# Will this change to a Trainium2 kernel pass its check?

The kernel runs 3 model parts in a row (ast, sdxl, stablelm) on the 8 cores of one Trainium2 chip. It is written with Tile and Bass and kept as a source tree under src/, which a build step joins into one file. The check builds it, runs it in the instruction-level simulator with the race detector on, and compares the outputs with a reference. The source before the change passes.

## The change

~~~diff
--- a/src/ast/attention.py
+++ b/src/ast/attention.py
@@ -13,11 +13,11 @@
     kqv(k, p, Split(f"ast{i}", HEADS, CHUNKS, BANKS, START, q_on_act=True, bias=lambda b: cols.by_layer("b_kq", i, b), warm=(2, 1)[i]), hooks)
 def out(k, p, i, filler, meanwhile=None):
     nc = k.nc
-    k.loaded(f"b_o{i}", nc.vector)
+    k.loaded(f"b_o{i}", nc.tensor)
     tally, mark = p.x_mark
     tally.wait(nc.vector, mark)
     bias, banks = p.wide_of("b_o", i), k.arena.banks[4:6]
-    seeds = [seed(k, bank, n, (0, p.x[:, at : at + n], bias[:, at : at + n])) for (_, _, at, n), bank in zip(PIECES, banks)]
+    seeds = [seed(k, bank, bias[:, at : at + n], (0, p.x[:, at : at + n])) for (_, _, at, n), bank in zip(PIECES, banks)]
     k.stream.ahead = 4
     k.stream.window(19, (k.pe, k.pe.at))
     filler()
--- a/src/ast/layer.py
+++ b/src/ast/layer.py
@@ -41,7 +41,7 @@
         if i == 0:
             mlp(k, p, i, False, warm, clear_rest)
         else:
-            mlp(k, p, i, True, warm, between={OWN_BLOCKS - 1: lambda: [stage() for stage in stages[3:]]})
+            mlp(k, p, i, True, warm, lambda: memory.send(k, sdxl), between={OWN_BLOCKS - 1: lambda: [stage() for stage in stages[3:]]})
 def gather(k, p, y0_all):
     tally, mark = p.x_mark
     tally.wait(k.nc.gpsimd, mark)
--- a/src/ast/plan.py
+++ b/src/ast/plan.py
@@ -60,7 +60,7 @@
         self.x_in = a.put("x_in", [OWN, WIDTH], BF16, SHARED + SHARED_PLAN["PT1"][0])
         self.x = a.kept("x", [OWN, WIDTH], F32, tag="ast_x")
         self.y0 = a.put("ast_y0", [OWN, WIDTH], BF16, KEPT + KEPT_PLAN["x"][0] + 3072)
-        self.wide = a.kept("wide", [OWN, 2 * len(WIDE_KEYS), WIDTH], BF16, tag="ast_wide")
+        self.wide = a.kept("wide", [1, 2 * len(WIDE_KEYS), WIDTH], BF16, tag="ast_wide")
         self.hTq = self.hT_all = a.shared("ast_hT", [P, DIE, CHUNKS, OWN], BF16)
         self.h_flat = a.shared("h_flat", [P, CHUNKS, UNIT], BF16, tag="ast_h_flat")
         self.Q = a.shared("Q", [P, 5 * UNIT], BF16)
@@ -78,12 +78,11 @@
         self.sums_in = a.shared("ast_sums", [P, CHUNKS, OWN], BF16)
         self.got = {}
         self.early, self.cols = Early(k), columns(k)
-    def wide_of(self, key, layer, cols=WIDTH):
-        return self.wide[:, WIDE_KEYS.index(key) * 2 + layer, :cols]
+    def wide_of(self, key, layer):
+        return self.wide[:, WIDE_KEYS.index(key) * 2 + layer, :]
     def load_wide(self, k, i, keys=WIDE_KEYS):
         for key in keys:
-            src = k.ins[f"ast_{key}"][i, :]
-            k.side(f"{key}{i}", self.wide_of(key, i, src.shape[0]), src.partition_broadcast(OWN))
+            k.side(f"{key}{i}", self.wide_of(key, i), k.ins[f"ast_{key}"][i : i + 1, :])
     def items(self, k, memory):
         first = [Side("x", lambda: k.side("x", self.x_in[:], k.ins["ast_x"][:, :]), 1536)]
         w = weights(k)
--- a/src/common/arena.py
+++ b/src/common/arena.py
@@ -28,8 +28,9 @@
     idle=(33024, 1024),
     lm_shift=(34048, 32),
     token=(34112, 64),
+    ones=(34176, 192),
 )
-KEPT_BYTES = 34176
+KEPT_BYTES = 34368
 SHARED = KEPT + KEPT_BYTES
 SHARED_PLAN = dict(
     Q=(0, 3840),
--- a/src/common/core.py
+++ b/src/common/core.py
@@ -1,5 +1,5 @@
 from src.common.arena import Arena
-from src.common.dims import BF16, P
+from src.common.dims import BF16, OWN, P
 from src.common.exchange import Exchange
 from src.common.stream import Stream
 from src.common.tally import Tally
@@ -15,10 +15,12 @@
         self.ident = self.arena.kept("ident", [P, P], BF16)
         self.idle = self.arena.kept("idle", [P, 512], BF16)
         self.token = self.arena.kept("token", [32, 4], BF16)
+        self.ones = self.arena.kept("ones", [1, OWN], BF16)
         self.stream = Stream(self)
         self.exchange = Exchange(self)
     def start_warm(self):
         self.dve.tick(self.nc.vector.memset(self.idle[:], 0.0))
+        self.dve.tick(self.nc.vector.memset(self.ones[:], 1.0))
         self.idle_mark = self.dve.at
     def warm(self, n, bank, cols=512):
         nc = self.nc
--- a/src/common/mlp.py
+++ b/src/common/mlp.py
@@ -32,10 +32,10 @@
     for _, name in c.groups[1:]:
         p.got[name] = ex.got(name)
 def seeds(k, p, c, pieces, banks):
-    k.loaded(c.wide[0], k.nc.vector)
+    k.loaded(c.wide[0], k.nc.tensor)
     tally, mark = p.x_mark
     tally.wait(k.nc.vector, mark)
-    return [seed(k, bank, n, (0, p.x[:, at : at + n], c.wide[1][:, at : at + n])) for (_, _, at, n), bank in zip(pieces, banks)]
+    return [seed(k, bank, c.wide[1][:, at : at + n], (0, p.x[:, at : at + n])) for (_, _, at, n), bank in zip(pieces, banks)]
 def weights(k, c, name, m, j):
     entry, chunk, block = c.entry(name, m, j)
     return k.stream.use(entry)[:, chunk, block * P : (block + 1) * P]
--- a/src/common/residual.py
+++ b/src/common/residual.py
@@ -1,13 +1,14 @@
-from src.common.dims import ALU, F32, OWN, P
+from src.common.dims import ALU, F32, OWN
 from src.common.norm import measure
-def seed(k, bank, cols, *sources):
+def seed(k, bank, bias, *sources):
     nc = k.nc
     k.dve.wait(nc.tensor, k.idle_mark)
     bank.claim(nc.tensor)
-    m = k.pe.tick(nc.tensor.matmul(bank.ap[:, :cols], lhsT=k.idle[:, :P], rhs=k.idle[:, :cols], start=True, stop=True))
+    m = k.pe.tick(nc.tensor.matmul(bank.ap[:OWN, : bias.shape[-1]], lhsT=k.ones[:], rhs=bias, start=True, stop=True))
     k.pe.wait(nc.vector, m)
-    for at, x, bias in sources:
-        k.dve.tick(nc.vector.tensor_tensor(bank.ap[:OWN, at : at + x.shape[-1]], x, bias, op=ALU.add))
+    for at, x in sources:
+        out = bank.ap[:OWN, at : at + x.shape[-1]]
+        k.dve.tick(nc.vector.tensor_tensor(out, out, x, op=ALU.add))
     return k.dve.at
 def accumulate(k, bank, cols, terms):
     for lhsT, rhs in terms:
--- a/src/sdxl/cross_attention.py
+++ b/src/sdxl/cross_attention.py
@@ -138,9 +138,10 @@
     divided.append(values(k, p, 1, done[1]))
     turn(k, p, 0, divided[0])
     divided.append(values(k, p, 2, done[2]))
-    k.loaded("sdxl_b_co", nc.vector)
+    k.loaded("sdxl_b_co", nc.tensor)
     bias, banks = p.wide_of("b_co"), k.arena.banks[0:4]
-    start = lambda n: seed(k, banks[n], PIECES[n][3], (0, *(t[:, PIECES[n][2] : PIECES[n][2] + PIECES[n][3]] for t in (p.x, bias))))
+    cols = [slice(at, at + n) for _, _, at, n in PIECES]
+    start = lambda n: seed(k, banks[n], bias[:, cols[n]], (0, p.x[:, cols[n]]))
     seeds = [start(0)]
     turn(k, p, 1, divided[1])
     seeds += [start(1), start(2)]
--- a/src/sdxl/layer.py
+++ b/src/sdxl/layer.py
@@ -8,7 +8,7 @@
 def attention(k, p, y0, x_mark, gather):
     p.x_mark = x_mark
     qkv(k, p, y0)
-    attend(k, p, HEADS, windows=(13, 13), after_v=lambda: (gather(), memory.send(k, p)), gelu=False)
+    attend(k, p, HEADS, windows=(26, 13), after_v=gather, gelu=False)
 def rest(k, p, y0, after_share, steps, meanwhile):
     p.load_wide(k, ("b_co", "b_down"))
     memory.clear_q2(k, p)
--- a/src/sdxl/plan.py
+++ b/src/sdxl/plan.py
@@ -30,8 +30,8 @@
         self.cols = self.columns(k)
         self.x = a.kept("x", [OWN, WIDTH], F32, tag="sdxl_x")
         self.y1 = a.kept("x", [OWN, WIDTH], BF16, tag="sdxl_y1")
-        self.wide = a.kept("wide", [OWN, len(WIDE_KEYS) - 1, WIDTH], BF16, tag="sdxl_wide")
-        self.b_down = a.kept("b_down", [OWN, WIDTH], BF16)
+        self.wide = a.kept("wide", [1, len(WIDE_KEYS) - 1, WIDTH], BF16, tag="sdxl_wide")
+        self.b_down = a.kept("b_down", [1, WIDTH], BF16)
         self.hTq, self.h_pair_read = a.shared("sdxl_hTq", [P, DIE, CHUNKS, OWN], BF16), None
         self.h_flat = a.shared("h_flat", [P, CHUNKS, UNIT], BF16, tag="sdxl_h_flat")
         self.Q, self.K, self.V, self.PT, self.mixn, self.mix_in = ast.Q, ast.K, ast.V, ast.PT, ast.mixn, ast.mix_in
@@ -69,5 +69,5 @@
     def load_wide(self, k, keys):
         k.dve.wait(k.nc.sync, k.dve.at)
         for key in keys:
-            k.side(f"sdxl_{key}", self.wide_of(key), k.ins[f"sdxl_{key}"][:].partition_broadcast(OWN))
+            k.side(f"sdxl_{key}", self.wide_of(key), k.ins[f"sdxl_{key}"][:].rearrange("(o n) -> o n", o=1))
 
--- a/src/sdxl/self_attention.py
+++ b/src/sdxl/self_attention.py
@@ -23,14 +23,14 @@
 def out(k, p, y0):
     nc, ex = k.nc, k.exchange
     bias, banks = p.wide_of("b_o"), k.arena.banks[0:4]
-    k.loaded("sdxl_b_o", nc.vector)
+    k.loaded("sdxl_b_o", nc.tensor)
     tally, mark = p.x_mark
     tally.wait(nc.vector, mark)
     def sources(at, cols):
         for a, z in ((at, min(at + cols, WRAP)), (max(at, WRAP), at + cols)):
             if a < z:
-                yield a - at, y0[:, a % WRAP : a % WRAP + z - a], bias[:, a:z]
-    seeds = [seed(k, bank, cols, *sources(at, cols)) for (_, _, at, cols), bank in zip(PIECES, banks)]
+                yield a - at, y0[:, a % WRAP : a % WRAP + z - a]
+    seeds = [seed(k, bank, bias[:, at : at + cols], *sources(at, cols)) for (_, _, at, cols), bank in zip(PIECES, banks)]
     k.stream.ahead = 5
     k.stream.window(52, (k.pe, k.pe.at))
     ex.sent("y0").wait(nc.scalar, ex.sent("y0").at)
~~~

## Review

The change moves biases from broadcast rows to a one-row tile, seeded by a matmul with ones, and moves memory.send. Which files make up src/?

~~~text
$ wc -l src/*
     1 src/NAME
    24 src/ast/attention.py
    13 src/ast/config.py
    49 src/ast/layer.py
    83 src/ast/mlp.py
    91 src/ast/plan.py
   206 src/build.py
   111 src/common/arena.py
   304 src/common/attend.py
    14 src/common/chip.py
    69 src/common/consts.py
    39 src/common/core.py
    16 src/common/dims.py
    84 src/common/exchange.py
    58 src/common/heads.py
   112 src/common/mlp.py
    87 src/common/norm.py
   135 src/common/qkv.py
    59 src/common/residual.py
    26 src/common/section.py
   102 src/common/stream.py
    26 src/common/tally.py
    36 src/main.py
    72 src/schedule.py
    14 src/sdxl/config.py
   150 src/sdxl/cross_attention.py
    22 src/sdxl/layer.py
    88 src/sdxl/memory.py
   100 src/sdxl/mlp.py
    72 src/sdxl/plan.py
    37 src/sdxl/self_attention.py
   136 src/stablelm/attention.py
    16 src/stablelm/config.py
    98 src/stablelm/heads.py
    42 src/stablelm/inputs.py
    63 src/stablelm/layer.py
    68 src/stablelm/output.py
   109 src/stablelm/plan.py
    49 src/stablelm/weights.py
  2881 total
~~~

The listing shows 39 files, with the memory layout likely in src/common/arena.py. Where do the new ones tile and SHARED lie?

~~~text
$ cat -n src/common/arena.py | sed -n '1,80p'
1	from src.common.dims import BANK, BF16, F32, P
2	from src.common.tally import Slot
3	RING = 91 * 1024
4	KEPT = RING
5	KEPT_PLAN = dict(
6	    ident=(0, 256),
7	    cols=(256, 1024),
8	    wide=(1280, 9216),
9	    x=(10496, 5120),
10	    memT=(15616, 4096),
11	    b_down=(15616, 2560),
12	    xn=(20736, 2560),
13	    hT=(23296, 1920),
14	    mix_in=(25216, 1920),
15	    stats=(27136, 192),
16	    small=(27328, 64),
17	    nm2=(27392, 64),
18	    nmb=(27456, 64),
19	    recs=(27520, 64),
20	    onehot=(27584, 1024),
21	    nmc=(28608, 64),
22	    nmcT=(28672, 1152),
23	    kvc=(29824, 832),
24	    lm_tables=(30656, 512),
25	    lm_cos=(31168, 384),
26	    lm_sin=(31840, 384),
27	    lm_masks=(32512, 512),
28	    idle=(33024, 1024),
29	    lm_shift=(34048, 32),
30	    token=(34112, 64),
31	)
32	KEPT_BYTES = 34176
33	SHARED = KEPT + KEPT_BYTES
34	SHARED_PLAN = dict(
35	    Q=(0, 3840),
36	    K=(3840, 7680),
37	    V=(11520, 3968),
38	    PT0=(15488, 4608),
39	    PT1=(20096, 4608),
40	    mixT=(24704, 2304),
41	    mixn0=(27008, 384),
42	    mixn1=(27392, 384),
43	    ast_hT=(49920, 4608),
44	    h_flat=(39680, 7680),
45	    sdxl_hTq=(54528, 7680),
46	    scratch=(30336, 2304),
47	    KTc=(33280, 2560),
48	    Vs=(27776, 2560),
49	    Vc=(35840, 3840),
50	    mem=(57600, 4096),
51	    q2=(7680, 3840),
52	    PTc=(39680, 3840),
53	    mix_tok=(27904, 2560),
54	    hT_all=(49920, 7680),
55	    sdxl_part=(21760, 7680),
56	    ast_hid=(39680, 4608),
57	    ast_part=(44288, 1536),
58	    ast_sums=(62208, 1536),
59	    sums_in=(39680, 10240),
60	    hid=(57600, 7680),
61	    act0=(65280, 768),
62	    act1=(66048, 768),
63	    lm_hT=(0, 3840),
64	    lm_xres=(3840, 2048),
65	    lm_K=(5888, 3072),
66	    lm_V=(8960, 2112),
67	    lm_K_far=(11520, 3072),
68	    lm_V_far=(14592, 2112),
69	    lm_Q=(16704, 3072),
70	    lm_wv=(29440, 10240),
71	    lm_cos0=(39680, 384),
72	    lm_cos1=(40064, 384),
73	    lm_sin0=(40448, 384),
74	    lm_sin1=(40832, 384),
75	    lm_PT0=(42752, 1344),
76	    lm_PT1=(44096, 1344),
77	    lm_mixT=(45440, 1536),
78	    lm_y=(46976, 2048),
79	    lm_mix_all=(49920, 6144),
80	    lm_vT=(60672, 1536),
~~~

The diff places ones at 34176, directly under SHARED, so SHARED moves up 192 bytes. Open hazards: dropped vector waits, moved send. How does the core set up its tiles, its start memsets and idle_mark?

~~~text
$ cat -n src/common/core.py | sed -n '1,39p'
1	from src.common.arena import Arena
2	from src.common.dims import BF16, P
3	from src.common.exchange import Exchange
4	from src.common.stream import Stream
5	from src.common.tally import Tally
6	class Core:
7	    def __init__(self, tc, ins, outs):
8	        self.tc, self.nc, self.ins, self.outs = tc, tc.nc, ins, outs
9	        self.pe = Tally(tc, "pe_done")
10	        self.act = Tally(tc, "act_done")
11	        self.dve = Tally(tc, "dve_done")
12	        self.pool = Tally(tc, "pool_done")
13	        self.loads = {}
14	        self.arena = Arena(tc.nc)
15	        self.ident = self.arena.kept("ident", [P, P], BF16)
16	        self.idle = self.arena.kept("idle", [P, 512], BF16)
17	        self.token = self.arena.kept("token", [32, 4], BF16)
18	        self.stream = Stream(self)
19	        self.exchange = Exchange(self)
20	    def start_warm(self):
21	        self.dve.tick(self.nc.vector.memset(self.idle[:], 0.0))
22	        self.idle_mark = self.dve.at
23	    def warm(self, n, bank, cols=512):
24	        nc = self.nc
25	        if not n:
26	            return
27	        self.dve.wait(nc.tensor, self.idle_mark)
28	        bank.claim(nc.tensor)
29	        for _ in range(n):
30	            nc.tensor.matmul(bank.ap[:, :cols], lhsT=self.idle[:, :P], rhs=self.idle[:, :cols], start=True, stop=True)
31	    def side(self, name, out, in_, queue=None):
32	        if name not in self.loads:
33	            self.loads[name] = Tally(self.tc, f"load_{name}")
34	        self.loads[name].tick((queue or self.nc.sync).dma_start(out=out, in_=in_), 16)
35	    def loaded(self, name, *engines):
36	        tally = self.loads[name]
37	        for eng in engines:
38	            tally.wait(eng, tally.at)
39	        return tally, tally.at
~~~

Core lines 20 to 22 tick the idle memset on vector and idle_mark follows the ticks. Which waits does memory.send use, and where does memT get written?

~~~text
$ cat -n src/sdxl/memory.py | sed -n '1,80p'
1	from src.common.dims import BF16, HEAD, P
2	from src.sdxl.config import MEM, MEM_CHUNKS, OWN_KV
3	def constants(k, p):
4	    nc = k.nc
5	    def pool(emit):
6	        k.pool.wait(nc.gpsimd, k.pool.at)
7	        k.pool.tick(emit())
8	    pool(lambda: nc.gpsimd.memset(p.Vc[:, :, HEAD], 1.0))
9	    pool(lambda: nc.gpsimd.memset(p.nmcT[:], 0.0))
10	    pool(lambda: nc.gpsimd.tensor_copy(p.onehot[:], k.ident[:, 0:4].unsqueeze(2).to_broadcast([P, 4, P])))
11	def clear_q2(k, p):
12	    nc = k.nc
13	    k.pe.wait(nc.gpsimd, k.pe.at)
14	    for side, rows in ((0, slice(HEAD, P)), (1, slice(0, HEAD))):
15	        k.pool.wait(nc.gpsimd, k.pool.at)
16	        k.pool.tick(nc.gpsimd.memset(p.q2[rows, :, side, :], 0.0))
17	def turn(k, p):
18	    nc, banks = k.nc, k.arena.banks
19	    k.loaded("mem", nc.tensor)
20	    for h in range(2):
21	        bank = banks[6 + h]
22	        bank.claim(nc.tensor)
23	        out = bank.ap.bitcast(BF16)
24	        for j in range(8):
25	            c = 8 * h + j
26	            ins = nc.tensor.transpose(out[:, j * P : (j + 1) * P], p.mem[:, c::MEM_CHUNKS], k.ident[:])
27	        k.pe.wait(nc.scalar, k.pe.tick(ins))
28	        dst = p.memT[:, 8 * h : 8 * h + 8, :]
29	        k.act.tick(nc.scalar.copy(dst, out.rearrange("p (c m) -> p c m", c=8)))
30	        bank.give(k.act)
31	    p.memT_mark = k.act.at
32	def make(k, p, stages):
33	    stages[0]()
34	    keys(k, p)
35	    stages[1]()
36	    values(k, p)
37	    stages[2]()
38	def keys(k, p):
39	    nc, bank = k.nc, k.arena.banks[0]
40	    w = k.stream.use("sdxl_ck")
41	    k.act.wait(nc.tensor, p.memT_mark)
42	    bank.claim(nc.tensor)
43	    for rows, col in ((P, 0), (OWN_KV - P, P)):
44	        for c in range(MEM_CHUNKS):
45	            ins = nc.tensor.matmul(
46	                bank.ap[:rows, col : col + MEM], lhsT=w[:, c, col : col + rows], rhs=p.memT[:, c, :], start=c == 0, stop=c == MEM_CHUNKS - 1
47	            )
48	    m = k.pe.tick(ins)
49	    k.stream.release("sdxl_ck", m)
50	    k.pe.wait(nc.scalar, m)
51	    k.act.tick(nc.scalar.copy(p.k_own[:, 0, :], bank.ap[:, :MEM]))
52	    k.act.tick(nc.scalar.copy(p.k_own[: OWN_KV - P, 1, :], bank.ap[: OWN_KV - P, MEM : 2 * MEM]))
53	    bank.give(k.act)
54	def values(k, p):
55	    nc, bank = k.nc, k.arena.banks[1]
56	    w = k.stream.use("sdxl_cv")
57	    bank.claim(nc.tensor)
58	    for c in range(MEM_CHUNKS):
59	        ins = nc.tensor.matmul(bank.ap[:, :OWN_KV], lhsT=p.memT[:, c, :], rhs=w[:, c, :], start=c == 0, stop=c == MEM_CHUNKS - 1)
60	    m = k.pe.tick(ins)
61	    k.stream.release("sdxl_cv", m)
62	    k.pe.wait(nc.scalar, m)
63	    k.act.tick(nc.scalar.copy(p.v_own[:], bank.ap[:, :OWN_KV]))
64	    bank.give(k.act)
65	    p.v_own_mark = k.act.at
66	def send(k, p):
67	    k.act.wait(k.nc.gpsimd, p.v_own_mark)
68	    k.exchange.send("memory", lambda me, to: key_moves(p, me) + value_moves(p, me))
69	    p.got["memory"] = k.exchange.got("memory")
70	def cuts(start, count, *steps):
71	    edges = {0, count}
72	    for origin, step in steps:
73	        edges |= {e for e in range(1, count) if (start + e - origin) % step == 0}
74	    edges = sorted(edges)
75	    return [(a, b - a) for a, b in zip(edges, edges[1:])]
76	def key_moves(p, me):
77	    out, first = [], OWN_KV * me
78	    for s, n in cuts(first, OWN_KV, (0, P), (first, P)):
79	        g = first + s
80	        out.append((p.k_own[s % P : s % P + n, s // P, :], p.KTc[g % P : g % P + n, g // P, :]))
~~~

The send is moved by the change in two layer files. In which order do the stages of ast run, and where are stages handed over in src/ast/layer.py?

~~~text
$ cat -n src/ast/layer.py | sed -n '1,49p'
1	from src.ast.attention import out, qkv
2	from src.ast.config import HEADS, LAYERS, OWN_BLOCKS, WIDTH
3	from src.ast.mlp import mlp
4	from src.common.attend import attend
5	from src.common.consts import clear_qk, ones_row
6	from src.common.dims import HEAD, OWN
7	from src.common.norm import measure
8	from src.sdxl import memory
9	def run(k, p, warm, constants, more_loads, stages, sdxl):
10	    nc = k.nc
11	    clear_qk(k, p.Q, p.K, p.V, slice(0, HEADS.units))
12	    loaded = k.loaded("x", nc.vector)
13	    for a in (0, 384):
14	        measure(k, p.x_in[:, a : a + 384], *loaded)
15	    k.warm(8, k.arena.banks[5])
16	    def first_steps():
17	        p.ones = ones_row(k, p.K, slice(0, HEADS.units))
18	        constants()
19	        p.x_mark = k.dve, k.dve.tick(nc.vector.tensor_copy(p.x[:, :WIDTH], p.x_in[:]))
20	    def clear_rest():
21	        rest = slice(HEADS.units, 5)
22	        clear_qk(k, p.Q, p.K, p.V, rest)
23	        ones_row(k, p.K, rest)
24	    for i in range(LAYERS):
25	        x = p.x_in if i == 0 else p.x
26	        if i == 0:
27	            qkv(k, p, i, x, lambda: (warm(5), p.early.turn(k.arena.banks[0])), dict(pair_a=first_steps, die_a=lambda: p.cols.turn(k.arena.banks[7])))
28	        else:
29	            qkv(k, p, i, x, warm, dict(pair_a=lambda: memory.turn(k, sdxl)))
30	            tally, mark = k.exchange.left("die_b")
31	            tally.wait(nc.sync, mark)
32	            more_loads()
33	        v_bias = lambda u, i=i: p.cols.by_layer("b_v", i, u)[:HEAD]
34	        attend(k, p, HEADS, windows=(22, 0), v_bias=v_bias)
35	        if i == 0:
36	            out(k, p, i, lambda: k.warm(4, k.arena.banks[3]), lambda: k.warm(2, k.arena.banks[3]))
37	        else:
38	            out(k, p, i, lambda: memory.make(k, sdxl, stages[:3]))
39	        if i == 1:
40	            sdxl.load_wide(k, ("b_o",))
41	        if i == 0:
42	            mlp(k, p, i, False, warm, clear_rest)
43	        else:
44	            mlp(k, p, i, True, warm, between={OWN_BLOCKS - 1: lambda: [stage() for stage in stages[3:]]})
45	def gather(k, p, y0_all):
46	    tally, mark = p.x_mark
47	    tally.wait(k.nc.gpsimd, mark)
48	    k.exchange.send("y0", lambda me, to: [(p.y0[:, :], y0_all[me * OWN : (me + 1) * OWN, :])] if to == 0 else [])
49	    k.exchange.got("y0")
~~~

What does the mlp of ast do with its positional arguments after warm, and when does it call the one that the change now fills with memory.send?

~~~text
$ cat -n src/ast/mlp.py | sed -n '1,80p'
1	from src.ast.config import CHUNKS, DOWN, EPS, NORM_BANKS, OWN_BLOCKS, PIECES, UP
2	from src.common.dims import OWN, P
3	from src.common.mlp import Mlp, Norm, hid_ready, hidden, seeds, share
4	from src.common.residual import accumulate, settle
5	SDXL_WRAP = 512
6	GROUPS = (((0,), None), ((1,), "pair"))
7	ENTRIES = OWN_BLOCKS // DOWN
8	def mlp(k, p, i, last, filler, after_share=None, between={}):
9	    cols = p.cols
10	    norm = Norm(EPS, lambda c: cols.get(("g_m", i), c), lambda c: cols.get(("b_m", i), c), NORM_BANKS, GROUPS)
11	    c = Mlp(
12	        f"ast{i}",
13	        CHUNKS,
14	        OWN_BLOCKS,
15	        gated=False,
16	        bias=lambda name, m: cols.get(("b_up", i), m),
17	        wide=(f"b_down{i}", p.wide_of("b_down", i)),
18	        norm=norm,
19	        entry=lambda name, m, j: (f"ast{i}_up{j // UP}", j % UP, m),
20	        done=lambda name, m: [f"ast{i}_up{n}" for n in range(CHUNKS // UP) if m == OWN_BLOCKS - 1],
21	        windows={6: (21, 29)[i]},
22	    )
23	    share(k, p, norm, p.x, filler)
24	    if after_share:
25	        after_share()
26	    hidden(k, p, c, between)
27	    marks = sibling(k, p, i, lambda: seeds(k, p, c, PIECES, k.arena.banks[4:6]))
28	    own(k, p, i, marks, p.y0 if last else p.x, cuts=(SDXL_WRAP,) if last else ())
29	def terms(k, p, i, slot, at, cols, entry):
30	    for n in range(DOWN):
31	        m = DOWN * entry + n
32	        hid_ready(k, p, m)
33	        yield p.hid[:, m, slot * OWN : (slot + 1) * OWN], k.stream.use(f"ast{i}_down{entry}")[:, n, at : at + cols]
34	def sibling(k, p, i, seeds):
35	    nc, ex, banks = k.nc, k.exchange, k.arena.banks[0:2]
36	    engines = ((nc.vector, k.dve), (nc.scalar, k.act))
37	    for bank, (eng, _) in zip(banks, engines):
38	        ex.sent("sum").wait(eng, ex.sent("sum").at)
39	        bank.claim(nc.tensor)
40	    for entry in range(ENTRIES):
41	        for half, bank in enumerate(banks):
42	            for j in range(CHUNKS // 2):
43	                col = (CHUNKS // 2 * half + j) * P
44	                out = bank.ap[:, j * OWN : (j + 1) * OWN]
45	                for n in range(DOWN):
46	                    m = DOWN * entry + n
47	                    hid_ready(k, p, m)
48	                    w = k.stream.use(f"ast{i}_down{entry}")[:, n, col : col + P]
49	                    ins = nc.tensor.matmul(
50	                        out, lhsT=w, rhs=p.hid[:, m, OWN : 2 * OWN], start=(entry, j, n) == (0, 0, 0), stop=m == OWN_BLOCKS - 1, skip_group_check=True
51	                    )
52	            if (entry, half) == (0, 1):
53	                marks = seeds()
54	            if entry == ENTRIES - 1:
55	                eng, tally = engines[half]
56	                k.pe.wait(eng, k.pe.tick(ins))
57	                dst = p.part[:, CHUNKS // 2 * half : CHUNKS // 2 * (half + 1), :].rearrange("p c n -> p (c n)")
58	                src = bank.ap[:, : CHUNKS // 2 * OWN]
59	                tally.tick(nc.vector.tensor_copy(dst, src) if eng is nc.vector else nc.scalar.copy(dst, src))
60	                bank.give(tally)
61	    for _, tally in engines:
62	        tally.wait(nc.gpsimd, tally.at)
63	    flat = lambda t: t.rearrange("p c n -> p (c n)")
64	    ex.send("sum", lambda me, to: [(flat(p.part[:]), flat(p.sums_in[:]))], distances=(1,))
65	    k.stream.window((11, 13)[i], (k.dve, k.dve.at), (k.act, k.act.at))
66	    return marks
67	def own(k, p, i, seeds, x, cuts):
68	    nc, banks = k.nc, k.arena.banks[4:6]
69	    for (_, _, at, cols), bank, mark in zip(PIECES, banks, seeds):
70	        k.dve.wait(nc.tensor, mark)
71	        for entry in range(ENTRIES):
72	            ins = accumulate(k, bank, cols, terms(k, p, i, 0, at, cols, entry))
73	    k.pe.tick(ins)
74	    for entry in range(ENTRIES):
75	        k.stream.release(f"ast{i}_down{entry}")
76	    tally, mark = k.exchange.got("sum")
77	    tally.wait(nc.tensor, mark)
78	    for (_, _, at, cols), bank in zip(PIECES, banks):
79	        for c in range(at // P, (at + cols) // P):
80	            out = bank.ap[:OWN, c * P - at : (c + 1) * P - at]
~~~

The plan of sdxl places wide and b_down. Which tiles does it create, and what do load_wide and wide_of do there?

~~~text
$ cat -n src/sdxl/plan.py | sed -n '1,72p'
1	from src.common.arena import KEPT, KEPT_PLAN, SHARED, SHARED_PLAN
2	from src.common.consts import Columns
3	from src.common.dims import BF16, DIE, F32, HEAD, OWN, P, UNIT
4	from src.common.heads import HeadRows
5	from src.common.stream import Entry, Grouped, Side, rows
6	from src.common.tally import Slot
7	from src.sdxl.config import CHUNKS, HEADS, MEM, MEM_CHUNKS, OWN_BLOCKS, OWN_KV, WIDTH
8	COLUMN_KEYS = ("g_a", "b_a", "g_c", "b_c", "g_m", "b_m", "b_gate", "b_up")
9	WIDE_KEYS = ("b_o", "b_co", "b_down")
10	def halves(k, key):
11	    w = k.ins[f"sdxl_w_{key}"]
12	    return [Entry(f"sdxl_{key}{i}", CHUNKS, rows(w, 0, CHUNKS, 640 * i, 640)) for i in range(2)]
13	def memory_weights(k):
14	    return [Entry(f"sdxl_{key}", MEM_CHUNKS, Grouped(k.ins[f"sdxl_w_{key}"], MEM_CHUNKS)) for key in ("ck", "cv")]
15	def weights(k):
16	    k_q_v = [rows(k.ins[f"sdxl_w_{key}"], 0, CHUNKS) for key in "kqv"]
17	    out = [Entry("sdxl_kq", CHUNKS, *k_q_v[:2]), Entry("sdxl_v", CHUNKS, k_q_v[2])]
18	    out += [Entry(f"sdxl_o{i}", CHUNKS, HeadRows(k.ins["sdxl_w_o"], HEADS, 640 * i, 640)) for i in range(2)]
19	    for key in ("cq", "co"):
20	        out += halves(k, key)
21	    for i in range(2):
22	        for key in ("gate", "up"):
23	            out.append(Entry(f"sdxl_{key}{i}", CHUNKS, rows(k.ins[f"sdxl_w_{key}"], 0, CHUNKS, 640 * i, 640)))
24	    out += [Entry(f"sdxl_down{i}", 5, rows(k.ins["sdxl_w_down"], 5 * i, 5)) for i in range(2)]
25	    return out
26	class Plan:
27	    def __init__(self, k, ast):
28	        a = k.arena
29	        self.got = ast.got
30	        self.cols = self.columns(k)
31	        self.x = a.kept("x", [OWN, WIDTH], F32, tag="sdxl_x")
32	        self.y1 = a.kept("x", [OWN, WIDTH], BF16, tag="sdxl_y1")
33	        self.wide = a.kept("wide", [OWN, len(WIDE_KEYS) - 1, WIDTH], BF16, tag="sdxl_wide")
34	        self.b_down = a.kept("b_down", [OWN, WIDTH], BF16)
35	        self.hTq, self.h_pair_read = a.shared("sdxl_hTq", [P, DIE, CHUNKS, OWN], BF16), None
36	        self.h_flat = a.shared("h_flat", [P, CHUNKS, UNIT], BF16, tag="sdxl_h_flat")
37	        self.Q, self.K, self.V, self.PT, self.mixn, self.mix_in = ast.Q, ast.K, ast.V, ast.PT, ast.mixn, ast.mix_in
38	        self.maxima = ast.maxima
39	        self.mixT = a.shared("mixT", [P, 3 * UNIT], BF16, tag="sdxl_mixT")
40	        self.mem = a.shared("mem", [MEM, MEM_CHUNKS * P], BF16)
41	        self.memT = a.kept("memT", [P, MEM_CHUNKS, MEM], BF16)
42	        self.k_own = a.kept("kvc", [P, 2, MEM], BF16, tag="k_own")
43	        self.v_own = a.put("v_own", [MEM, OWN_KV], BF16, KEPT + KEPT_PLAN["kvc"][0] + 512)
44	        self.KTc = a.shared("KTc", [P, CHUNKS, MEM], BF16)
45	        self.Vs = a.shared("Vs", [MEM, WIDTH], BF16)
46	        self.Vc = a.shared("Vc", [MEM, 2 * CHUNKS, HEAD + 2], BF16)
47	        self.onehot = a.kept("onehot", [P, 4, P], BF16)
48	        self.q2 = a.shared("q2", [P, CHUNKS, 2, OWN], BF16)
49	        self.nmc = a.kept("nmc", [OWN, 2 * CHUNKS], BF16)
50	        self.nmcT = a.kept("nmcT", [P, 3, 2 * OWN], BF16)
51	        self.PTc = a.shared("PTc", [P, 2 * CHUNKS, OWN], BF16)
52	        self.mix_tok = a.shared("mix_tok", [OWN, 2 * CHUNKS, HEAD], BF16)
53	        self.rec = a.kept("stats", [OWN, 2 * CHUNKS], F32, tag="sdxl_rec")
54	        self.hT_all = a.shared("hT_all", [P, 4, CHUNKS, OWN], BF16)
55	        self.acts = [Slot(a.shared(f"act{i}", [P, UNIT], BF16)[:]) for i in range(2)]
56	        self.hid = a.shared("hid", [P, OWN_BLOCKS, 4 * OWN], BF16)
57	        self.part = a.shared("sdxl_part", [P, 3, WIDTH], BF16)
58	        self.sums_in = a.shared("sums_in", [OWN, 4, WIDTH], BF16)
59	    def wide_of(self, key):
60	        return self.b_down[:] if key == "b_down" else self.wide[:, WIDE_KEYS.index(key), :]
61	    def columns(self, k):
62	        parts = [(key, k.ins[f"sdxl_{key}"][:]) for key in COLUMN_KEYS]
63	        return Columns(k, "sdxl", KEPT + KEPT_PLAN["cols"][0] + 480, parts, SHARED + SHARED_PLAN["scratch"][0] + 512)
64	    def memory_items(self, k):
65	        return [
66	            Side("mem", lambda: k.side("mem", self.mem[:], k.ins["sdxl_mem"][:, :]), 4096),
67	            *memory_weights(k),
68	        ]
69	    def load_wide(self, k, keys):
70	        k.dve.wait(k.nc.sync, k.dve.at)
71	        for key in keys:
72	            k.side(f"sdxl_{key}", self.wide_of(key), k.ins[f"sdxl_{key}"][:].partition_broadcast(OWN))
~~~

The send moves from sdxl attention to ast layer 1 right after share. It lands in KTc and Vs of all cores, at 33280 and 27776. Which ast tiles occupy these bytes?

~~~text
$ cat -n src/ast/plan.py | sed -n '1,80p'
1	from src.ast.config import CHUNKS, DOWN, HEADS, LAYERS, OWN_BLOCKS, UP, WIDTH
2	from src.common.heads import HeadRows, V_COLS
3	from src.common.arena import KEPT, KEPT_PLAN, SHARED, SHARED_PLAN
4	from src.common.consts import Columns
5	from src.common.dims import BF16, DIE, F32, HEAD, OWN, P, UNIT
6	from src.common.stream import Entry, Grouped, Side, rows
7	from src.common.tally import Slot
8	EARLY_KEYS = ("g_a", "b_a")
9	GROUP = 3
10	COLUMN_KEYS = ("g_m", "b_m", "b_up")
11	WIDE_KEYS = ("b_o", "b_down")
12	OWN_HEADS = HEADS.units * HEAD
13	class Early:
14	    def __init__(self, k):
15	        self.k, n = k, len(EARLY_KEYS) * LAYERS * CHUNKS // GROUP
16	        self.rows = k.arena.put("ast_early_rows", [n, GROUP * P], BF16, SHARED + SHARED_PLAN["PT0"][0])
17	        self.cols = k.arena.put("ast_early_cols", [P, GROUP, n], F32, KEPT + KEPT_PLAN["cols"][0])
18	    def load(self, queue):
19	        for i, key in enumerate(EARLY_KEYS):
20	            src = self.k.ins[f"ast_{key}"].rearrange("l (g x) -> (l g) x", x=GROUP * P)
21	            n = src.shape[0]
22	            self.k.side("early", self.rows[n * i : n * (i + 1), :], src, queue)
23	    def turn(self, bank):
24	        k, nc, n = self.k, self.k.nc, self.rows.shape[0]
25	        k.loaded("early", nc.tensor)
26	        k.pool.wait(nc.tensor, k.ident_mark)
27	        bank.claim(nc.tensor)
28	        out = bank.ap.bitcast(BF16)[:, : GROUP * n]
29	        for c in range(GROUP):
30	            ins = nc.tensor.transpose(out[:, c * n : (c + 1) * n], self.rows[:, c::GROUP], k.ident[:n, :n])
31	        k.pe.wait(nc.vector, k.pe.tick(ins))
32	        m = k.dve.tick(nc.vector.tensor_copy(self.cols[:].rearrange("p c n -> p (c n)"), out))
33	        bank.give(k.dve)
34	        for eng in (nc.vector, nc.scalar):
35	            k.dve.wait(eng, m)
36	    def get(self, key, layer, chunk):
37	        g, c = divmod(chunk, GROUP)
38	        n = CHUNKS // GROUP
39	        at = (EARLY_KEYS.index(key) * LAYERS + layer) * n + g
40	        return self.cols[:, c, at : at + 1]
41	def columns(k):
42	    parts = [(key, k.ins[f"ast_{key}"].rearrange("l n -> (l n)")) for key in COLUMN_KEYS]
43	    b_k, b_q, b_v = (k.ins[f"ast_b_{key}"] for key in "kqv")
44	    parts.append(("b_kq", [(0, 0, b_k[:, 0:P]), (2, 0, b_k[:, P:]), (2, HEAD, b_q[:, :HEAD]), (4, 0, b_q[:, HEAD:])]))
45	    parts.append(("b_v", [(0, 0, b_v[:, 0:P]), (2, 0, b_v[:, HEAD:]), (4, 0, b_v[:, P:]), (4, HEAD, b_v[:, :HEAD])]))
46	    return Columns(k, "ast", KEPT + KEPT_PLAN["cols"][0] + 96, parts, SHARED + SHARED_PLAN["scratch"][0] + 256)
47	def weights(k):
48	    out = []
49	    for i in range(LAYERS):
50	        of = lambda key: k.ins[f"ast_w_{key}"][i]
51	        out.append(Entry(f"ast{i}_kq", CHUNKS, Grouped(of("k"), GROUP), Grouped(of("q"), GROUP)))
52	        out.append(Entry(f"ast{i}_v", CHUNKS, Grouped(of("v"), GROUP)))
53	        out.append(Entry(f"ast{i}_o", CHUNKS, HeadRows(of("o"), HEADS)))
54	        out += [Entry(f"ast{i}_up{n}", UP, rows(of("up"), UP * n, UP)) for n in range(CHUNKS // UP)]
55	        out += [Entry(f"ast{i}_down{n}", DOWN, rows(of("down"), DOWN * n, DOWN)) for n in range(OWN_BLOCKS // DOWN)]
56	    return out
57	class Plan:
58	    def __init__(self, k):
59	        a = k.arena
60	        self.x_in = a.put("x_in", [OWN, WIDTH], BF16, SHARED + SHARED_PLAN["PT1"][0])
61	        self.x = a.kept("x", [OWN, WIDTH], F32, tag="ast_x")
62	        self.y0 = a.put("ast_y0", [OWN, WIDTH], BF16, KEPT + KEPT_PLAN["x"][0] + 3072)
63	        self.wide = a.kept("wide", [OWN, 2 * len(WIDE_KEYS), WIDTH], BF16, tag="ast_wide")
64	        self.hTq = self.hT_all = a.shared("ast_hT", [P, DIE, CHUNKS, OWN], BF16)
65	        self.h_flat = a.shared("h_flat", [P, CHUNKS, UNIT], BF16, tag="ast_h_flat")
66	        self.Q = a.shared("Q", [P, 5 * UNIT], BF16)
67	        self.K = a.shared("K", [P, 2, 5, UNIT], BF16)
68	        self.V = a.shared("V", [P, 2, 3, 5, V_COLS], BF16)
69	        self.mixT = a.shared("mixT", [P, 2 * UNIT], BF16, tag="ast_mixT")
70	        self.mix_in = a.kept("mix_in", [P, 10, OWN], BF16)
71	        self.maxima = (a.kept("nm2", [P, 2, 3, 2], F32), a.kept("nmb", [P, 2, 4], BF16), a.kept("recs", [P, 2, 4], F32))
72	        self.mixn = [Slot(a.shared(f"mixn{i}", [P, 3, HEAD], BF16)[:]) for i in range(2)]
73	        self.PT = [Slot(a.shared(f"PT{i}", [P, 6, UNIT], BF16)[:]) for i in range(2)]
74	        self.h_pair_read = None
75	        self.hid = a.shared("ast_hid", [P, OWN_BLOCKS, 2 * OWN], BF16)
76	        self.acts = None
77	        self.part = a.shared("ast_part", [P, CHUNKS, OWN], BF16)
78	        self.sums_in = a.shared("ast_sums", [P, CHUNKS, OWN], BF16)
79	        self.got = {}
80	        self.early, self.cols = Early(k), columns(k)
~~~

No ast tile was printed inside 27776 to 30336 or 33280 to 35840. Where are memory arrivals, past and drain waited on, and who uses k.ones or idle_mark?

~~~text
$ grep -rnE '"memory"|"past"|drain\(|past\(|k\.ones|idle_mark|sbuf_base' src
src/sdxl/mlp.py:17:        lands_on=("k0", "k", "v", *HEADS.arrivals(), "memory", "past"),
src/sdxl/mlp.py:31:    tally, mark = p.got["past"]
src/sdxl/memory.py:68:    k.exchange.send("memory", lambda me, to: key_moves(p, me) + value_moves(p, me))
src/sdxl/memory.py:69:    p.got["memory"] = k.exchange.got("memory")
src/sdxl/memory.py:85:    tally, mark = p.got["memory"]
src/schedule.py:39:        a.got["past"] = k.exchange.past()
src/schedule.py:62:        k.exchange.drain()
src/common/arena.py:90:        self.start = nc.sbuf_base - TOTAL if nc.sbuf_base >= TOTAL else 0
src/common/core.py:22:        self.idle_mark = self.dve.at
src/common/core.py:27:        self.dve.wait(nc.tensor, self.idle_mark)
src/common/mlp.py:26:        ex.drain(*c.lands_on)
src/common/exchange.py:63:    def past(self):
src/common/exchange.py:64:        k, n = self.k, self.sent("past").at // ENGINES
src/common/exchange.py:65:        k.dve.wait(self.nc.gpsimd, k.idle_mark)
src/common/exchange.py:66:        self.send("past", lambda me, to: [(k.idle[:32, 0:1], k.token[:, n : n + 1])], distances=(DIE,))
src/common/exchange.py:67:        return self.got("past")
src/common/exchange.py:68:    def drain(self, *names):
src/common/attend.py:13:        ex.drain("k0", "k", "v")
src/common/attend.py:21:            p.got["past"] = ex.past()
src/common/qkv.py:44:            tally, mark = p.got["past"]
src/common/residual.py:5:    k.dve.wait(nc.tensor, k.idle_mark)
src/stablelm/layer.py:40:    ex.drain()
~~~

Which scratch tiles does src/stablelm/plan.py place, and do they meet Vs or KTc?

~~~text
$ cat -n src/stablelm/plan.py | sed -n '30,109p'
30	        self.masks = a.kept("lm_masks", [P, 2, P], BF16)
31	        self.hT = a.kept("hT", [P, XN_CHUNKS, OWN], BF16, tag="lm_hT_own")
32	        self.shift, self.bias = a.kept("lm_shift", [P, CHUNKS], BF16), a.kept("nmcT", [P, 3 * PAIRS], F32, tag="lm_bias")
33	        self.bias_marks, self.times = {}, {}
34	        self.wv = a.shared("lm_wv", [P, XN_CHUNKS, OWN_COLS], BF16)
35	        self.wk, self.wk_last = a.kept("wide", [P, XN_CHUNKS - 1, OWN_COLS], BF16, tag="lm_wk"), a.kept("onehot", [P, OWN_COLS], BF16, tag="lm_wk9")
36	        self.hT_all = a.shared("lm_hT", [P, DIE, XN_CHUNKS, OWN], BF16)
37	        self.xres = a.shared("lm_xres", [P, 2, OWN_COLS], BF16)
38	        self.mix_all = a.shared("lm_mix_all", [P, DIE, PAIRS, LOCAL], BF16)
39	        self.K_far, self.V_far = a.shared("lm_K_far", [P, HEADS, LOCAL], BF16), a.shared("lm_V_far", [P, 2, HEADS, HEAD + 2], BF16)
40	        self.K, self.Q = (a.shared(n, [P, HEADS, LOCAL], BF16) for n in ("lm_K", "lm_Q"))
41	        self.V = a.shared("lm_V", [P, 2, HEADS, HEAD + 2], BF16)
42	        self.turns = [(a.shared(f"lm_cos{i}", [P, LOCAL], BF16, tag=f"lm_raw_cos{i}"), a.shared(f"lm_sin{i}", [P, LOCAL], BF16, tag=f"lm_raw_sin{i}")) for i in range(2)]
43	        self.vT = a.shared("lm_vT", [P, PAIRS, LOCAL], BF16)
44	        self.mix = a.shared("lm_mix", [P, 2, HEADS, HEAD], BF16)
45	        self.PT = [Slot(a.shared(f"lm_PT{i}", [P, 7 * PART], BF16)[:]) for i in range(2)]
46	        self.mixT = a.shared("lm_mixT", [P, PAIRS, LOCAL], BF16)
47	        self.x_odd = a.shared("lm_x_odd", [OWN, Y_WIDTH], BF16)
48	        self.y = a.shared("lm_y", [P, 2, OWN_COLS], BF16)
49	        self.nmb, self.recs = a.kept("nmb", [P, HEADS, 2], BF16, tag="lm_nmb"), sdxl.maxima[2]
50	        self.rows = [k.nc.dram_tensor(f"y2_{t}", [n, cols], BF16) for t, (_, n, cols) in enumerate(OUT)]
51	        scratch = SHARED + SHARED_PLAN["scratch"][0] + 1024
52	        self.angles = a.put("lm_angles", [P, 2, 3, ROTARY], BF16, scratch)
53	        self.anglesT = a.put("lm_anglesT", [32, 2, POSITIONS], BF16, scratch + 192)
54	    def columns(self, k):
55	        parts = [(key, k.ins[f"stablelm_{key}"][:]) for key in COLUMN_KEYS]
56	        return Columns(k, "lm", KEPT + KEPT_PLAN["cols"][0] + 832, parts, SHARED + SHARED_PLAN["scratch"][0] + 768)
57	    def load_angles(self, k, queue):
58	        for i, key in enumerate(("cos", "sin")):
59	            src = k.ins[f"stablelm_{key}"]
60	            k.side("lm_angles", self.angles[:, i, 0:2, :], src[0 : 2 * P, :].rearrange("(c p) f -> p c f", p=P), queue)
61	            k.side("lm_angles", self.angles[: POSITIONS - 2 * P, i, 2, :], src[2 * P :, :], queue)
62	    def load_table(self, k):
63	        table = k.nc.inline_tensor(tables(), name="lm_table")
64	        k.loads["lm_table"] = Tally(k.tc, "load_lm_table")
65	        k.loads["lm_table"].tick(k.nc.gpsimd.dma_start(out=self.tables[:], in_=table[:]), 16)
66	def constants(k, p, bank_a, bank_b):
67	    nc, pool = k.nc, nc_pool(k)
68	    def columns():
69	        p.cols.turn(bank_b)
70	        first = p.cols.first["b_a"]
71	        p.shift_mark = k.dve.tick(nc.vector.tensor_copy(p.shift[:], p.cols.cols[:, first : first + CHUNKS]))
72	        for t, value in ((p.cos, 0.0), (p.sin, 0.0), (p.anglesT, 1.0)):
73	            k.dve.tick(nc.vector.memset(t[:], value))
74	        k.dve.wait(nc.vector, k.dve.at)
75	        pool(lambda: nc.gpsimd.memset(p.masks[:], 0.0))
76	        for i, sign in ((0, 1), (1, -1)):
77	            pool(
78	                lambda: nc.gpsimd.affine_select(
79	                    out=p.masks[:, i], in_=p.masks[:, i], pattern=[[-sign, P]], compare_op=ALU.is_ge, fill=NEVER, base=0, channel_multiplier=sign
80	                )
81	            )
82	    def turn(i):
83	        k.loaded("lm_angles", nc.tensor)
84	        bank_a.claim(nc.tensor)
85	        out = bank_a.ap.bitcast(BF16)
86	        for c in range(3):
87	            n = min(P, POSITIONS - c * P)
88	            ins = nc.tensor.transpose(out[:ROTARY, c * P : c * P + n], p.angles[:n, i, c, :], k.ident[:n, :n])
89	        k.pe.wait(nc.vector, k.pe.tick(ins))
90	        p.turned_mark = k.dve.tick(nc.vector.tensor_copy(p.anglesT[:ROTARY, i, :], out[:ROTARY, :POSITIONS]))
91	        bank_a.give(k.dve)
92	    def spread(i):
93	        k.loaded("lm_table", nc.tensor)
94	        k.dve.wait(nc.tensor, p.turned_mark)
95	        bank_b.claim(nc.tensor)
96	        ins = nc.tensor.matmul(bank_b.ap[:, :POSITIONS], lhsT=p.tables[:32, P:], rhs=p.anglesT[:, i, :], start=True, stop=True)
97	        k.pe.wait(nc.vector, k.pe.tick(ins))
98	        for arm in nc.vector.switch_core_id(n=ARMS):
99	            first = LOCAL * (rank_of(arm) // DIE)
100	            n = min(LOCAL, POSITIONS - first)
101	            nc.vector.tensor_copy((p.cos, p.sin)[i][:, :n], bank_b.ap[:, first : first + n]).then_inc(k.dve.sem, 1)
102	        k.dve.expect(1)
103	        bank_b.give(k.dve)
104	    return [columns, lambda: turn(0), lambda: (spread(0), turn(1)), lambda: spread(1)]
105	def nc_pool(k):
106	    def run(emit):
107	        k.pool.wait(k.nc.gpsimd, k.pool.at)
108	        k.pool.tick(emit())
109	    return run
~~~

The lm scratch is clear of Vs and KTc. The seed writes rows below OWN where it once wrote all 128. Which rows of the seeded bank do accumulate, settle and project touch, and what do they wait for?

~~~text
$ cat -n src/common/residual.py | sed -n '1,59p'
1	from src.common.dims import ALU, F32, OWN, P
2	from src.common.norm import measure
3	def seed(k, bank, cols, *sources):
4	    nc = k.nc
5	    k.dve.wait(nc.tensor, k.idle_mark)
6	    bank.claim(nc.tensor)
7	    m = k.pe.tick(nc.tensor.matmul(bank.ap[:, :cols], lhsT=k.idle[:, :P], rhs=k.idle[:, :cols], start=True, stop=True))
8	    k.pe.wait(nc.vector, m)
9	    for at, x, bias in sources:
10	        k.dve.tick(nc.vector.tensor_tensor(bank.ap[:OWN, at : at + x.shape[-1]], x, bias, op=ALU.add))
11	    return k.dve.at
12	def accumulate(k, bank, cols, terms):
13	    for lhsT, rhs in terms:
14	        ins = k.nc.tensor.matmul(bank.ap[:OWN, :cols], lhsT=lhsT, rhs=rhs, start=False, stop=True, skip_group_check=True)
15	    return ins
16	def project(k, p, layer, lhs, pieces, banks, seeds, phases, meanwhile=None, ready={}):
17	    nc = k.nc
18	    def part(piece, bank, these):
19	        entry, col, _, cols = piece
20	        w = k.stream.use(f"{layer}{entry}")
21	        def terms():
22	            for c in these:
23	                if c in ready:
24	                    ready[c][0].wait(nc.tensor, ready[c][1])
25	                yield lhs[:, c, :], w[:, c, col : col + cols]
26	        return accumulate(k, bank, cols, terms())
27	    for n, (these, arrival) in enumerate(phases):
28	        last = n == len(phases) - 1
29	        if last and meanwhile:
30	            meanwhile()
31	        if arrival:
32	            arrival[0].wait(nc.tensor, arrival[1])
33	        if last:
34	            break
35	        for piece, bank, mark in zip(pieces, banks, seeds):
36	            k.dve.wait(nc.tensor, mark)
37	            part(piece, bank, these)
38	    for n, (piece, bank, mark) in enumerate(zip(pieces, banks, seeds)):
39	        entry, _, at, cols = piece
40	        k.dve.wait(nc.tensor, mark)
41	        m = k.pe.tick(part(piece, bank, these))
42	        if n + 1 == len(pieces) or pieces[n + 1][0] != entry:
43	            k.stream.release(f"{layer}{entry}", m)
44	        settle(k, p, p.x, bank, at, cols)
45	def settle(k, p, x, bank, at, cols, cuts=()):
46	    nc, m = k.nc, k.pe.at
47	    edges = [at] + [c for c in cuts if at < c < at + cols] + [at + cols]
48	    rounded = x.dtype != F32
49	    if not rounded:
50	        for a, z in zip(edges, edges[1:]):
51	            measure(k, bank.ap[:OWN, a - at : z - at], k.pe, m)
52	        k.dve.wait(nc.scalar, k.dve.at)
53	    k.pe.wait(nc.scalar, m)
54	    p.x_mark = k.act, k.act.tick(nc.scalar.copy(x[:, at : at + cols], bank.ap[:OWN, :cols]))
55	    bank.give(k.act)
56	    k.norm.placed.append((at, *p.x_mark))
57	    if rounded:
58	        for a, z in zip(edges, edges[1:]):
59	            measure(k, x[:, a:z], *p.x_mark)
~~~

Which engine writes wk, the tile in the place of wide, and after which waits against the reads of the bias?

~~~text
$ cat -n src/stablelm/weights.py | sed -n '1,49p'
1	from src.common.dims import ACTF, ALU, P
2	from src.stablelm.config import CHUNKS, PAIRS, XN_CHUNKS
3	NAMES = ("q", "k", "v")
4	HALF = CHUNKS // 2
5	def chunk(k, name, c, eng=None):
6	    return k.stream.use(f"lm_{name}{c // HALF}", eng)[:, c % HALF, :]
7	def scaled(k, p, name, c):
8	    if name == "v":
9	        return p.wv[:, c, :]
10	    if name == "k":
11	        return p.wk[:, c, :] if c < p.wk.shape[1] else p.wk_last[:]
12	    return chunk(k, name, c)
13	def biases(k, p, name, bank):
14	    nc, at = k.nc, PAIRS * NAMES.index(name)
15	    k.dve.wait(nc.tensor, p.shift_mark)
16	    if not p.bias_marks:
17	        bank.claim(nc.tensor)
18	    for b in range(PAIRS):
19	        for c in range(CHUNKS):
20	            lhsT = chunk(k, name, c)[:, b * P : (b + 1) * P]
21	            ins = nc.tensor.matmul(bank.ap[:, at + b : at + b + 1], lhsT=lhsT, rhs=p.shift[:, c : c + 1], start=c == 0, stop=c == CHUNKS - 1)
22	    p.bias_marks[name] = k.pe.tick(ins)
23	def add_biases(k, p, bank):
24	    nc, first = k.nc, p.cols.first["b_q"]
25	    k.pe.wait(nc.vector, max(p.bias_marks.values()))
26	    n = PAIRS * len(NAMES)
27	    p.bias_mark = k.dve.tick(nc.vector.tensor_tensor(p.bias[:], bank.ap[:, :n], p.cols.cols[:, first : first + n], op=ALU.add))
28	    bank.give(k.dve)
29	def gain(p, c):
30	    return p.cols.get("g_a", c)
31	def times(k, p, name, c, on_act=False):
32	    nc, eng = k.nc, k.nc.scalar if on_act else k.nc.vector
33	    w, out = chunk(k, name, c, eng), scaled(k, p, name, c)
34	    if name == "q":
35	        k.pe.wait(eng, p.bias_marks[name])
36	    if on_act:
37	        p.times[name, c] = k.act, k.act.tick(nc.scalar.activation(out, w, ACTF.Identity, scale=gain(p, c)))
38	    else:
39	        p.times[name, c] = k.dve, k.dve.tick(nc.vector.tensor_scalar(out, w, gain(p, c), None, ALU.mult))
40	def fold(k, p, name, c):
41	    V, again, out = k.nc.vector, chunk(k, name, c + XN_CHUNKS, k.nc.vector), scaled(k, p, name, c)
42	    tally, mark = p.times[name, c]
43	    tally.wait(V, mark)
44	    if name == "q":
45	        k.pe.wait(V, p.bias_marks[name])
46	    k.dve.tick(V.scalar_tensor_tensor(out, again, gain(p, c + XN_CHUNKS), out, ALU.mult, ALU.add))
47	def steps(k, p, name):
48	    out = [lambda c=c: times(k, p, name, c) for c in range(XN_CHUNKS)]
49	    return out + [lambda c=c: fold(k, p, name, c) for c in range(CHUNKS - XN_CHUNKS)]
~~~

The last lines showed DVE writing wk over wide in times and fold. Does the changed kernel pass the check?

## Verdict

1. Seeding moves the bias into a one-row matmul with ones; DVE then adds x in place. PE waits for the load and idle_mark (now after the ones memset), claims the bank; DVE waits for m. accumulate and settle touch rows up to OWN, so the unseeded rows are not read there.
2. Bias overwrite: sdxl load_wide waits k.dve.at on sync. Bias reads are now PE's, but the DVE add ticks after waiting for m, so that wait still covers them. wk in the place of wide is written by DVE in times and fold, likewise after m.
3. Memory: ones lies at 34176 to 34368, and SHARED moves with KEPT_BYTES.
4. The risk that weighs most is the early memory send. It waits for v_own_mark, set in memory.make before mlp. It lands in Vs (27776 to 30336) and KTc (33280 to 35840); printed ast tiles and scratch users avoid both (mixn1 ends at 27776, scratch starts at 30336). The sdxl mlp drains memory in its share.
5. Open, weighed as small: the ordering of KTc reads on PE (the end of memory.py was not read).

Forecast: passes.

## The check

~~~text
tile_stack_ast_sdxl_stablelm.py: 37 modules, 2717 lines
Relative error of output 0 in the simulator: 3.935e-03
Relative error of output 1 in the simulator: 4.765e-03
Relative error of output 2 in the simulator: 5.059e-03
1 passed
~~~

## What the pass rests on

The check passed, with relative errors of 3.935e-03, 4.765e-03 and 5.059e-03. The change makes DVE read the bank that PE has just seeded, after a wait for the tick of the matmul. What does the check report when the wait of DVE for m is taken away from seed?

In seed, k.pe.wait(nc.vector, m) orders the matmul that writes the bias into the bank before the DVE tensor_tensor that reads the bank and writes it back with x added. It also lets the later k.dve.at waits of sdxl load_wide cover the reads of the bias by PE. The wait of DVE for x_mark concerns x, not this matmul. Without the wait for m, DVE can access the bank beside or before the matmul, so the race detector should report a data race on PSUM.

~~~diff
--- a/src/common/residual.py
+++ b/src/common/residual.py
@@ -5,7 +5,6 @@
     k.dve.wait(nc.tensor, k.idle_mark)
     bank.claim(nc.tensor)
     m = k.pe.tick(nc.tensor.matmul(bank.ap[:OWN, : bias.shape[-1]], lhsT=k.ones[:], rhs=bias, start=True, stop=True))
-    k.pe.wait(nc.vector, m)
     for at, x in sources:
         out = bank.ap[:OWN, at : at + x.shape[-1]]
         k.dve.tick(nc.vector.tensor_tensor(out, out, x, op=ALU.add))
~~~

The build should succeed and the run in the simulator should fail with a RaceCondition between the bias matmul on PE and the tensor_tensor on DVE in seed, on a PSUM bank, likely first in the out projection of ast layer 0.

~~~text
tile_stack_ast_sdxl_stablelm.py: 37 modules, 2716 lines
E   concourse.bass_interp.WorkerRaceCondition: Worker process crashed during simulation: 1 (exit code 1), 2 (exit code 1), 3 (exit code 1), 4 (exit code 1), 5 (exit code 1), 6 (exit code 1), 7 (exit code 1), 8 (exit code 1)
E   Worker 1 raised bass_rust.PsumBankConflict: PSUM bank conflict (core 0): DVE READ(psum) and the earlier PE WRITE(psum) both use PSUM bank 4, partitions 0-31, and nothing orders them: the earlier instruction is PE instruction #237 and engine DVE is only synchronized with PE instructions through #236. Two engines may not access one 2048-byte PSUM bank within the same 32-partition quadrant at the same time, reads included and whether or not their bytes overlap (here partitions 0-95 on PE and 0-95 on DVE): the bank is one single-ported RAM per partition and the hardware does not arbitrate. On trn2 the NEFF runs to completion and NRT reports TRAINIUM_NC_ERROR_TYPE_PSUM_COLLISION (NRT_EXEC_COMPLETED_WITH_ERR, code 1004), a colliding read can return corrupted data and a colliding Activation or DVE write is mostly dropped; measured for every pairing of a PE write, an Activation read or write and a DVE read or write in one block, clean across quadrants and across banks. Order the two with a semaphore wait, or put them on different banks. (neuron-cc's scheduler fences such pairs, in a pass
E   Prior Instruction I-4187 :  PE Matmult wait:S[load_b_o0]>=16 out=[dt.float32@psum_set+2048:[[4096, 96], [1, 384]]] in=[dt.bfloat16@timed_kernel/ast_wide_106_set:[[3072, 1], [1, 384]], dt.bfloat16@timed_kernel/ones_98_set:[[96, 1], [1, 96]]] start_tensor_calc=True stop_tensor_calc=True tile_size=(32, 128) tile_position=(0, 0)  update:S[pe_done]++1 layer=timed_kernel
E   Current Instruction I-4188 : DVE TensorTensor out=[dt.float32@psum_set+2048:[[4096, 96], [1, 384]]] in=[dt.float32@psum_set+2048:[[4096, 96], [1, 384]], dt.float32@timed_kernel/ast_x_104_set:[[768, 96], [1, 384]]] op=AluOpType.add  update:S[dve_done]++1 layer=timed_kernel
E   Prior WRITE AP: PhysicalAccessPattern(ap=[[4096, 96], [1, 384]], offset=2048, dtype=dt.float32, dynamic_ap_info=None, memref='psum', memsetref='psum_set', shape_register=None, bass_ap=None)
E   Current READ AP: PhysicalAccessPattern(ap=[[4096, 96], [1, 384]], offset=2048, dtype=dt.float32, dynamic_ap_info=None, memref='psum', memsetref='psum_set', shape_register=None, bass_ap=None)
E   Prior Instruction Traceback:
E     File "test_sim_stack_ast_sdxl_stablelm.py", line 1161, in test_tile_stack_ast_sdxl_stablelm
E       _rtest()
E     File "test_sim_stack_ast_sdxl_stablelm.py", line 867, in test_tile_stack_ast_sdxl_stablelm
E       _ret = tile_stack_ast_sdxl_stablelm_kernel(tc, ins, outs)
E     File "src/main.py:36, in tile_stack_ast_sdxl_stablelm_kernel
E       schedule__run(tc, ins, outs)
E     File "src/schedule.py:50, in schedule__run
E       ast_layer__run(k, a, warm, constants, more_loads, stages, s)
E     File "src/ast/layer.py:36, in ast_layer__run
E       ast_attention__out(k, p, i, lambda: k.warm(4, k.arena.banks[3]), lambda: k.warm(2, k.arena.banks[3]))
E     File "src/ast/attention.py:20, in ast_attention__out
E       seeds = [common_residual__seed(k, bank, bias[:, at : at + n], (0, p.x[:, at : at + n])) for (_, _, at, n), bank in zip(ast_config__PIECES, banks)]
E     File "src/common/residual.py:7, in common_residual__seed
E       m = k.pe.tick(nc.tensor.matmul(bank.ap[:common_dims__OWN, : bias.shape[-1]], lhsT=k.ones[:], rhs=bias, start=True, stop=True))
E   Current Instruction Traceback:
E     File "test_sim_stack_ast_sdxl_stablelm.py", line 1161, in test_tile_stack_ast_sdxl_stablelm
E       _rtest()
E     File "test_sim_stack_ast_sdxl_stablelm.py", line 867, in test_tile_stack_ast_sdxl_stablelm
E       _ret = tile_stack_ast_sdxl_stablelm_kernel(tc, ins, outs)
E     File "src/main.py:36, in tile_stack_ast_sdxl_stablelm_kernel
E       schedule__run(tc, ins, outs)
E     File "src/schedule.py:50, in schedule__run
E       ast_layer__run(k, a, warm, constants, more_loads, stages, s)
E     File "src/ast/layer.py:36, in ast_layer__run
E       ast_attention__out(k, p, i, lambda: k.warm(4, k.arena.banks[3]), lambda: k.warm(2, k.arena.banks[3]))
E     File "src/ast/attention.py:20, in ast_attention__out
E       seeds = [common_residual__seed(k, bank, bias[:, at : at + n], (0, p.x[:, at : at + n])) for (_, _, at, n), bank in zip(ast_config__PIECES, banks)]
E     File "src/common/residual.py:10, in common_residual__seed
E       k.dve.tick(nc.vector.tensor_tensor(out, out, x, op=common_dims__ALU.add))
E   (The other workers' errors are in this exception's `raised`, and on stderr.)
1 failed
~~~

## Why

In src/common/residual.py, the changed seed lets PE write the bias into a PSUM bank, and DVE then adds x in place; k.pe.wait(nc.vector, m) on pe_done orders the two. The changed kernel passed with that wait. Without it, worker 1 raised PsumBankConflict in the out projection of ast layer 0: PE instruction #237, the matmul, writes bank 4, and DVE, which reads that bank, was synchronized with PE only through #236. The runs do not isolate the earlier memory send, the placement of ones, the larger window or the bias loads.

In these runs, seed held where DVE waited for the tick of the PE matmul on the same bank before its add, and the changed seed failed where that wait was gone.

Read before the verdict: src/common/arena.py:1-80, src/common/core.py:1-39, src/sdxl/memory.py:1-80, src/ast/layer.py:1-49, src/ast/mlp.py:1-80, src/sdxl/plan.py:1-72, src/ast/plan.py:1-80, src/stablelm/plan.py:30-109, src/common/residual.py:1-59, src/stablelm/weights.py:1-49.
